# Will this change to a Trainium2 kernel pass its check?

The kernel runs 3 model parts in a row (internvit, dcn, santa) on the 8 cores of one Trainium2 chip. It is written with Tile and Bass and kept as a source tree under src/, which a build step joins into one file. The check builds it, runs it in the instruction-level simulator with the race detector on, and compares the outputs with a reference. The source before the change passes.

## The change

~~~diff
--- a/src/common/exchange.py
+++ b/src/common/exchange.py
@@ -12,8 +12,8 @@
         sem = self._sem()
         return sem, self.cc.remote_dma_broadcast_einops(out, mine, remote_sem=sem, repeat=pattern)
     def gather_shared(self, shared, out, mine):
-        self.landed(self.gather(shared[:, :, :], mine, "R p c -> S R p c"), shared[:, :, :])
-        self.tc.nc.sync.dma_start(out=out, in_=shared.rearrange("r p c -> p r c"))
+        self.landed(self.gather(shared[:, :, :], mine, "R p c -> S p R c"), shared[:, :, :])
+        self.tc.nc.sync.dma_start(out=out, in_=shared.rearrange("p r c -> p (r c)"))
     def swap(self, out, mine, pattern):
         sem = self._sem()
         return sem, self.cc.remote_dma_broadcast_einops(out, mine, remote_sem=sem, rearrange=pattern)
--- a/src/internvit/enter.py
+++ b/src/internvit/enter.py
@@ -16,14 +16,14 @@
         proj.scale_weights(col)
         proj.constants(pp[1][:, 1, :], col)
         warm(k, pp[2][:, 1, :], 12)
-        for b in range(8):
-            norm.scale(b)
-            norm.turn(b)
-            if b == 4:
-                xa = [norm.out[i] for i in range(4)]
-                f.pe.wait(proj.const, col)
-                heads = proj.heads(1, 0, pp[1][:, 0, :], xa)
-        proj.spread(1, 0, pp[1][:, 0, :], heads)
+        for b in range(9):
+            if b < 8:
+                norm.scale(b)
+            if b:
+                norm.turn(b - 1)
+        xa = [norm.out[i] for i in range(4)]
+        f.pe.wait(proj.const, col)
+        proj.spread(1, 0, pp[1][:, 0, :], proj.heads(1, 0, pp[1][:, 0, :], xa))
         xb = [norm.out[i] for i in range(4, 8)]
         proj.spread(0, 0, pp[1][:, 1, :], proj.heads(0, 0, pp[1][:, 1, :], xa))
         f.pe.wait(*proj.done[1, 0])
--- a/src/internvit/feed.py
+++ b/src/internvit/feed.py
@@ -19,10 +19,10 @@
         for i in range(4):
             ins = nc.scalar.activation(self.m.hid[:, 4 * g + i, :], self.banks[g][:, i, :], ACT.Gelu_apprx_tanh, bias=self.k.late.col(cfg.N + "b_up", 4 * g + i))
         self.out[g] = f.act.tick(ins)
-def down(k, f, m, pair, hid):
+def down(k, f, m, pair, hid, blocks=range(16)):
     nc = k.nc
     out = pair[:].rearrange("p b (m q) -> p (b m) q", m=4)
-    for j in range(16):
+    for j in blocks:
         w = k.stream.view(f"down{j // 4}")
         if hid:
             f.pe.wait(hid[j // 4])
--- a/src/internvit/ln1.py
+++ b/src/internvit/ln1.py
@@ -1,7 +1,7 @@
 import concourse.bass as bass
 from src.internvit import config as cfg
 from src.common.types import ACT, ALU, LOG_EXP, P
-DVE_COPIES = (3, 5)
+DVE_COPIES = (3, 6)
 def statistics(k, v):
     nc, ins, c = k.nc, k.ins, k.c
     with k.flows.section("vit_statistics") as f:
--- a/src/internvit/mlp.py
+++ b/src/internvit/mlp.py
@@ -1,7 +1,6 @@
 from src.internvit import config as cfg
 from src.internvit.feed import Up, down
 from src.internvit.norm2 import Half
-from src.common.pe import warm
 from src.common.types import ALU, GELU, wide
 def first(k, v, m):
     nc, pp = k.nc, k.arena.pp
@@ -30,8 +29,9 @@
         f.finish(b.varied, m.xhB, m.sqB, m.rsB, k.c.ones)
         f.finish(b.carried, m.rsB, m.cB, m.x2B, v.xb, m.db)
         f.finish(up.out[3], pp[0], pp[1])
-        share(k, f, m, "A", pp[2], down(k, f, m, pp[2], up.out), b.carried)
+        share(k, f, m, "A", pp[2], down(k, f, m, pp[2], up.out), b.carried, 0)
 def second_up(k, m, beside, fold):
+    pp = k.arena.pp
     with k.flows.section("vit_up_b") as f:
         beside(f)
         up = Up(k, f, m, "B")
@@ -39,19 +39,16 @@
             up.part(g)
             up.gelu(g)
         fold(f)
-        warm(k, k.arena.pp[2][:, 0, :], 40)
-        f.pool.wait(up.done[3])
-        add(k, f, m, "A")
-        m0 = up.done[3]
-        f.finish(m0, m.hB, *(k.stream.slot(f"up{j}") for j in range(4)))
-        f.finish(up.out[3], m.hid, k.late.cols, k.arena.pp[0], k.arena.pp[1])
-        f.end(k.arena.pp[2], k.c.ones, lanes=("pe",))
+        d = down(k, f, m, pp[3], up.out, range(8))
+        f.finish(d, m.hid, pp[3], *(k.stream.slot(f"down{j}") for j in range(2)))
+        f.finish(up.done[3], m.hB, *(k.stream.slot(f"up{j}") for j in range(4)))
+        f.finish(up.out[3], k.late.cols, pp[0], pp[1])
 def second_down(k, m):
     with k.flows.section("vit_down_b") as f:
-        done = down(k, f, m, k.arena.pp[3], None)
+        done = down(k, f, m, k.arena.pp[3], None, range(8, 16))
         k.stream.issue(f, "sd3", done)
-        share(k, f, m, "B", k.arena.pp[3], done, None)
-def share(k, f, m, h, pair, done, carried):
+        share(k, f, m, "B", k.arena.pp[3], done, None, 2)
+def share(k, f, m, h, pair, done, carried, first):
     nc = k.nc
     out = pair[:].rearrange("p b (m q) -> p (b m) q", m=4)
     ls = wide(k.late.block(cfg.N + "ls_m", cfg.KB), cfg.OWN)
@@ -62,11 +59,9 @@
     f.dve.wait(t)
     o = f.dve.tick(nc.vector.tensor_add(c[:], c[:], x2[:]))
     f.finish(o, c, x2, pair, k.late.cols)
-    f.finish(done, m.hid, *(k.stream.slot(f"down{j}") for j in range(4)))
-def add(k, f, m, h):
-    c, g, y = (getattr(m, n + h) for n in ("c", "g", "y0"))
-    f.finish(f.pool.tick(k.nc.gpsimd.tensor_tensor(y[:], c[:], g[:], ALU.add)), c, g, y)
-def total(k, m):
-    with k.flows.section("vit_total_b") as f:
-        add(k, f, m, "B")
+    f.finish(done, m.hid, *(k.stream.slot(f"down{j}") for j in range(first, 4)))
+def total(k, m, h):
+    with k.flows.section("vit_total_" + h) as f:
+        c, g, y = (getattr(m, n + h) for n in ("c", "g", "y0"))
+        f.finish(f.pool.tick(k.nc.gpsimd.tensor_tensor(y[:], c[:], g[:], ALU.add)), c, g, y)
 
--- a/src/santa/mlp.py
+++ b/src/santa/mlp.py
@@ -1,14 +1,16 @@
 from src.santa.down import down
 from src.santa.up import Norm, spread, up
+from src.common.pe import warm
 def run(k, s):
     nc, pp = k.nc, k.arena.pp
     with k.flows.section("santa_mlp") as f:
         rows = spread(k, f, s, pp[2])
+        warm(k, pp[2][:, 1, :], 16)
         norm = Norm(k, f, s, rows)
         hid = up(k, f, s, norm, [pp[i // 2][:, i % 2, :].rearrange("p (m q) -> p m q", m=2) for i in range(4)])
         f.sp.wait(norm.h[3])
         z, last = down(k, f, s, hid, [pp[2 + i // 2][:, i % 2, :] for i in range(4)])
-        f.finish(hid[-1], pp[0], pp[1], s.tt, s.mr, s.mv, s.rs, s.yall, s.st3all, k.tail.cols, k.c.eps5)
+        f.finish(hid[-1], pp[0], pp[1], s.tt, s.mr, s.mv, s.rs, s.yall, s.st3all, k.tail.cols, k.c.eps5, k.c.ones)
         f.finish(last[0], pp[2], pp[3])
         f.finish(last[1], pp[2], pp[3])
         f.finish(z, s.hid, s.h, k.c.identf, *(k.stream.slot(f"s{n}{j}") for n in "ud" for j in range(4)))
--- a/src/schedule.py
+++ b/src/schedule.py
@@ -26,7 +26,7 @@
     more += [(s, over("rows2", splan.ROWS_Y1, 8, 2)), (s, over("rows3", splan.ROWS_Y2, 10))]
     for layer, tensors in more:
         vars(layer).update(vars(tensors))
-    d.shared = {n + h: k.nc.dram_tensor(f"all_{n}{h}", [8, P, 512], BF16, addr_space="Shared") for n, h in (("h1", "A"), ("x1", "B"), ("h1", "B"))}
+    d.shared = {n + h: k.nc.dram_tensor(f"all_{n}{h}", [P, 8, 512], BF16, addr_space="Shared") for n in ("x1", "h1") for h in "AB"}
     k.early = Pack(k, vit.EARLY, v.pk0, v.cols0, v.cols0b)
     k.late = Pack(k, vit.LATE, v.pk1, v.cols1, v.cols1b)
     k.tail = Pack(k, dcn.COLUMNS + santa.COLUMNS, d.pk2, d.cols2)
@@ -46,7 +46,7 @@
         rows(o[0:P, :].rearrange("p (r c) -> p r c", r=8), s.every2[:])
         rows(o[P:192, :].rearrange("p (r c) -> p r c", r=8), s.every3[0:64])
 def arrivals(v, m, d, s):
-    return [v.mrall, v.gotA, v.gotB, *(getattr(m, n + h) for n in "hg" for h in "AB"), d.yT, d.x1allA, *d.shared.values(), d.stallA, d.stallB, d.h2allA, d.h2allB, s.st3all, s.yall, s.every0, s.every1, s.got0, s.got1, s.every2, s.every3]
+    return [v.mrall, v.gotA, v.gotB, *(getattr(m, n + h) for n in "hg" for h in "AB"), d.yT, *d.shared.values(), d.stallA, d.stallB, d.h2allA, d.h2allB, s.st3all, s.yall, s.every0, s.every1, s.got0, s.got1, s.every2, s.every3]
 def pair(line, out, mine):
     line.landed(line.to_sibling(out, mine), out)
 def run(k):
@@ -64,15 +64,17 @@
         vmlp.first(k, v, m)
         pair(line, m.hB[:, 1], m.hB[:, 0])
         pair(line, m.gA[:], m.sA[:])
+        vmlp.total(k, m, "A")
+        line.landed(line.gather(d.yT[:], m.y0A[:], "R p k j -> S p R k j"), d.yT[:])
         vmlp.second_up(k, m, lambda f: weights.load_rows(k, f, d, (s.bd, santa.N + "b_down")), lambda f: weights.fold(k, f))
-        line.landed(line.gather(d.yT[:], m.y0A[:], "R p k j -> S p R k j"), d.yT[:])
+        cross0.run(k, d)
+        for h in "AB":
+            for n in ("x1", "h1"):
+                t, src = getattr(d, f"{n}all{h}"), getattr(d, ("x1h" if n == "x1" else n) + h)
+                line.gather_shared(d.shared[n + h], t[:].rearrange("p r m c -> p (r m c)"), src[:].rearrange("p m c -> p (m c)"))
         vmlp.second_down(k, m)
         pair(line, m.gB[:], m.sB[:])
-        cross0.run(k, d)
-        line.landed(line.gather(d.x1allA[:], d.x1hA[:], "R p m c -> S p R m c"), d.x1allA[:])
-        for n, src, t in (("h1A", d.h1A, d.h1allA), ("x1B", d.x1hB, d.x1allB), ("h1B", d.h1B, d.h1allB)):
-            line.gather_shared(d.shared[n], t[:].rearrange("p r m c -> p r (m c)"), src[:].rearrange("p m c -> p (m c)"))
-        vmlp.total(k, m)
+        vmlp.total(k, m, "B")
         cross1.run(k, d)
         for h in "AB":
             for n, pattern in (("stall", "R p b c -> S p R b c"), ("h2all", "R p c -> S p R c")):
~~~

## Review

The diff adds warm(k, pp[2][:, 1, :], 16) in src/santa/mlp.py between spread(k, f, s, pp[2]) and Norm, both imported from src/santa/up.py. Which part of pp[2] does spread write, what does it return, and who reads those rows after the new warm call?

~~~text
$ cat -n src/santa/up.py | sed -n '1,60p'
1	from src.santa import config as cfg
2	from src.common.types import ACT, ALU, GELU, P
3	def spread(k, f, s, bank):
4	    nc, c = k.nc, k.c
5	    for b in range(3):
6	        ins = nc.vector.bn_aggr(s.mv[:, b, :], s.st3all[:, :, b, :])
7	    m = f.dve.tick(ins)
8	    f.act.wait(m)
9	    r = f.act.tick(nc.scalar.activation(s.rs[:], s.mv[:, :, 1], ACT.Ln, bias=c.eps5[:]))
10	    f.act.wait(r)
11	    r = f.act.tick(nc.scalar.activation(s.rs[:], s.rs[:], ACT.Exp, scale=-0.5))
12	    nc.scalar.preload_act_table_set(GELU)
13	    f.pe.wait(m, r)
14	    for i in range(2):
15	        for b in range(3):
16	            col = s.mv[:, b, 0:1] if i == 0 else s.rs[:, b : b + 1]
17	            ins = nc.tensor.matmul(bank[:, i, 64 * b : 64 * b + 64], col.broadcast_to([P, P]), c.identf[:, 1::2], start=b == 0, stop=b == 2, skip_group_check=True)
18	    m = f.pe.tick(ins)
19	    f.dve.wait(m)
20	    return f.dve.tick(nc.vector.tensor_copy(s.mr[:], bank[:, :, 0:192]))
21	class Norm:
22	    def __init__(self, k, f, s, spread):
23	        self.k, self.f, self.s, self.spread, self.h = k, f, s, spread, {}
24	    def block(self, j):
25	        k, f, s, nc = self.k, self.f, self.s, self.k.nc
26	        t = s.tt[:, j % 4, :]
27	        f.dve.wait(self.spread, self.h.get(j - 4))
28	        m = f.dve.tick(nc.vector.tensor_tensor(t, s.yall[:, j // 2, j % 2, :], s.mr[:, 0, :], ALU.subtract))
29	        f.dve.wait(m)
30	        m = f.dve.tick(nc.vector.tensor_tensor(t, t, s.mr[:, 1, :], ALU.mult))
31	        f.act.wait(m)
32	        self.h[j] = f.act.tick(nc.scalar.activation(s.h[:, j, :], t, ACT.Identity, bias=k.tail.col(cfg.N + "b_m", j), scale=k.tail.col(cfg.N + "g_m", j)))
33	def up(k, f, s, norm, banks):
34	    nc = k.nc
35	    w = [k.stream.view(f"su{j}") for j in range(4)]
36	    def mul(m, j):
37	        return nc.tensor.matmul(banks[m // 2][:, m % 2, 0:192], w[j // 4][:, j % 4, m * P : (m + 1) * P], s.h[:, j, :], start=j == 0 and m % 2 == 0, stop=j == 15, skip_group_check=True)
38	    for j in range(12):
39	        norm.block(j)
40	        f.pe.wait(norm.h[j])
41	        for m in range(8):
42	            mul(m, j)
43	    for j in range(12, 16):
44	        norm.block(j)
45	    out = []
46	    for bank in range(4):
47	        for m in (2 * bank, 2 * bank + 1):
48	            for j in range(12, 16):
49	                f.pe.wait(norm.h[j])
50	                ins = mul(m, j)
51	        f.act.wait(f.pe.tick(ins))
52	        for m in (2 * bank, 2 * bank + 1):
53	            out.append(f.act.tick(nc.scalar.activation(s.hid[:, m, :], banks[bank][:, m % 2, 0:192], ACT.Gelu_apprx_tanh, bias=k.tail.col(cfg.N + "b_up", m))))
54	    return out
~~~

spread (src/santa/up.py:14-20) writes columns 0:192 of both halves on PE, and DVE at line 20 copies bank[:, :, 0:192] to s.mr; Norm.block reads s.mr. No PE wait on that copy stands in these lines before warm. src/santa/mlp.py imports warm from src.common.pe: which columns of the half does it write, and does it wait?

~~~text
$ cat -n src/common/pe.py | sed -n '1,60p'
1	from src.common.types import P
2	def warm(k, bank, n):
3	    for _ in range(n):
4	        k.nc.tensor.matmul(bank[:, 0:P], k.c.ones[:], k.c.ones[:], start=True, stop=True)
~~~

warm writes columns 0:P of its half on PE with no wait, so it overlaps the columns 0:192 that DVE copies at src/santa/up.py:20. The diff takes pp from k.arena in src/santa/mlp.py. Does src/common/arena.py place pp as PSUM pairs where half 1 is that same memory?

~~~text
$ cat -n src/common/arena.py | sed -n '1,60p'
1	from types import SimpleNamespace
2	from concourse import mybir
3	from src.common.types import BF16, F32, P
4	SLOTS, SLOT_BYTES = 15, 8192
5	CONST_BYTES = 1536
6	LATE_SLOTS, LATE_AT = 4, 8192
7	RING_AT = 0
8	CONST_AT = RING_AT + SLOTS * SLOT_BYTES
9	WORK_AT = CONST_AT + CONST_BYTES
10	WORK_BYTES = 86 * 1024
11	TOTAL = WORK_AT + WORK_BYTES
12	SIZE = {F32: 4, BF16: 2}
13	class Arena:
14	    def __init__(self, nc, stack):
15	        self.nc = nc
16	        base = -(-nc.sbuf_base // 32) * 32
17	        stack.enter_context(nc.sbuf_tensor("arena", [P, TOTAL + 32], mybir.dt.uint8))
18	        assert base + TOTAL <= nc.sbuf_usable_end
19	        self.base = base
20	        self.ring = [self._at(f"ring{i}", [SLOT_BYTES // 2], BF16, RING_AT + i * SLOT_BYTES) for i in range(SLOTS)]
21	        self.ring += [self._at(f"ring{SLOTS + i}", [SLOT_BYTES // 2], BF16, WORK_AT + LATE_AT + i * SLOT_BYTES) for i in range(LATE_SLOTS)]
22	        self.pp = [nc.alloc_psum_tensor(f"pp{i}", [P, 2, 512], F32) for i in range(4)]
23	    def over_slots(self, layer, places, slot, n=1):
24	        return self.place(layer, places, RING_AT + slot * SLOT_BYTES, n * SLOT_BYTES)
25	    def _at(self, name, free, dtype, offset):
26	        return self.nc.alloc_sbuf_tensor_at(name, [P, *free], dtype, offset=self.base + offset)
27	    def place(self, layer, places, area=WORK_AT, limit=WORK_BYTES):
28	        out = SimpleNamespace()
29	        for name, (free, dtype, offset) in places.items():
30	            size = SIZE[dtype]
31	            for n in free:
32	                size *= n
33	            assert offset % 32 == 0 and offset + size <= limit, (layer, name, offset, size)
34	            setattr(out, name, self._at(f"{layer}_{name}", free, dtype, area + offset))
35	        return out
~~~

src/common/arena.py:22 makes each pp an alloc_psum_tensor of [P, 2, 512] F32, so warm at columns 0:128 of half 1 shares bytes with the copy's 0:192. The sections of the diff come from k.flows.section: which file defines section, wait, tick and finish, and who else uses warm?

~~~text
$ grep -rnE 'def (section|wait|tick|finish|end|landed|_sem|gather|issue)\b|class |warm\(|ORDER|order' src
src/internvit/norm2.py:4:class Half:
src/internvit/norm2.py:40:    def finish(self):
src/internvit/feed.py:3:class Up:
src/internvit/mlp.py:42:        warm(k, k.arena.pp[2][:, 0, :], 40)
src/internvit/half_b.py:35:        warm(k, pp[3][:, 0, :], 24)
src/internvit/enter.py:18:        warm(k, pp[2][:, 1, :], 12)
src/internvit/attend.py:6:class Attend:
src/internvit/qkv.py:3:class Project:
src/internvit/ln1.py:45:class Norm1:
src/dcn/finish.py:64:        warm(k, pp[0][:, 0, :], 8)
src/common/params.py:2:class Pack:
src/common/arena.py:13:class Arena:
src/common/flow.py:4:class Lane:
src/common/flow.py:7:    def tick(self, ins):
src/common/flow.py:11:    def wait(self, *marks):
src/common/flow.py:16:class Flow:
src/common/flow.py:25:    def finish(self, mark, *tensors):
src/common/flow.py:27:    def end(self, *tensors, lanes=ENGINES):
src/common/flow.py:31:class Flows:
src/common/flow.py:38:    def section(self, name):
src/common/stream.py:1:class Stream:
src/common/stream.py:19:    def issue(self, flow, upto, credit=None):
src/common/exchange.py:5:class Line:
src/common/exchange.py:8:    def _sem(self):
src/common/exchange.py:11:    def gather(self, out, mine, pattern):
src/common/exchange.py:38:    def landed(self, arrival, *tiles):
src/common/exchange.py:40:class Exchange:
src/common/pe.py:2:def warm(k, bank, n):
src/common/kernel.py:6:class Kernel:
src/santa/up.py:21:class Norm:
src/build.py:43:class Module:
src/build.py:112:            self.edit(n.lineno, line.index(n.name.encode(), line.index(b"class " if isinstance(n, ast.ClassDef) else b"def ", n.col_offset) + 4), n.name, self.prefix + n.name)
src/build.py:179:    order, begun = [], set()
src/build.py:185:            if x not in begun and (x in m.strong or not any(needs(x, y, set()) for y in begun - set(order))):
src/build.py:187:        order.append(name)
src/build.py:193:    for name in order:
src/build.py:202:    print(f"{target.name}: {len(order)} modules, {len(out)} lines")
~~~

The definitions stand in src/common/flow.py: Lane with tick and wait, Flow with finish and end, Flows with section; warm has other users, in half_b.py, enter.py and dcn/finish.py. Does flow.py order PE after a DVE tick within a section without an explicit wait, and what do finish and end register between sections?

~~~text
$ cat -n src/common/flow.py | sed -n '1,80p'
1	from contextlib import contextmanager
2	ENGINES = ("pe", "act", "dve", "pool", "sp")
3	SETS = 3
4	class Lane:
5	    def __init__(self, eng, sem, section):
6	        self.eng, self.sem, self.section, self.n, self.seen = eng, sem, section, 0, {}
7	    def tick(self, ins):
8	        ins.then_inc(self.sem, 1)
9	        self.n += 1
10	        return (self.sem, self.n, self.section)
11	    def wait(self, *marks):
12	        for mark in marks:
13	            if mark is not None and mark[2] == self.section and self.seen.get(id(mark[0]), 0) < mark[1]:
14	                self.seen[id(mark[0])] = mark[1]
15	                self.eng.wait_ge(mark[0], mark[1])
16	class Flow:
17	    def __init__(self, done, lanes, section):
18	        self.done, self.lanes, self.section, self.loads = done, lanes, section, {}
19	        for name, lane in lanes.items():
20	            setattr(self, name, lane)
21	    def load(self, lane, sem, out, in_):
22	        lane.eng.dma_start(out=out, in_=in_).then_inc(sem, 16)
23	        self.loads[sem] = self.loads.get(sem, 0) + 16
24	        return (sem, self.loads[sem], self.section)
25	    def finish(self, mark, *tensors):
26	        self.done.setdefault(mark[:2], []).extend(t[:] for t in tensors)
27	    def end(self, *tensors, lanes=ENGINES):
28	        for name in lanes:
29	            if self.lanes[name].n:
30	                self.finish((self.lanes[name].sem, self.lanes[name].n), *tensors)
31	class Flows:
32	    def __init__(self, tc):
33	        nc = tc.nc
34	        self.tc, self.count = tc, 0
35	        self.engines = dict(pe=nc.tensor, act=nc.scalar, dve=nc.vector, pool=nc.gpsimd, sp=nc.sync)
36	        self.sems = [{e: tc.alloc_semaphore(f"{e}{i}") for e in ENGINES} for i in range(SETS)]
37	    @contextmanager
38	    def section(self, name):
39	        sems = self.sems[self.count % SETS]
40	        self.count += 1
41	        done = {}
42	        flow = Flow(done, {e: Lane(self.engines[e], sems[e], self.count) for e in ENGINES}, self.count)
43	        with self.tc.tile_critical(name=name, done=done):
44	            yield flow
45	            for lane in flow.lanes.values():
46	                if lane.n:
47	                    done.setdefault((lane.sem, lane.n), [])
48	            for sem, n in flow.loads.items():
49	                done.setdefault((sem, n), [])
~~~

flow.py shows wait only where a line asks, inside tile_critical; done maps marks to tensors. So no line read orders warm after the copy at src/santa/up.py:20. The diff also leaves partial sums of down in pp[3] across cross0.run: which lines of src/dcn use pp, in cross0 or elsewhere?

~~~text
$ grep -rnE 'pp\[[0-3i2 ]|arena\.pp|banks\[|start=' src/dcn
src/dcn/rows.py:3:    nc, pp = k.nc, k.arena.pp
src/dcn/rows.py:4:    banks = [pp[1][:, i, :].bitcast(BF16) for i in range(2)]
src/dcn/rows.py:7:        bank = banks[b % 2]
src/dcn/rows.py:20:    f.finish(free[0], vm.y0r, y0a, pp[1])
src/dcn/rows.py:21:    f.finish(free[1], y0a, pp[1])
src/dcn/cross0.py:8:            ins = k.nc.tensor.matmul(bank[:, m, :], w[:, j, m * P : (m + 1) * P], rhs(j), start=j == 0, stop=j == n - 1)
src/dcn/cross0.py:13:    nc, pp = k.nc, k.arena.pp
src/dcn/cross0.py:15:        const = weights.columns(k, f, d, pp[0][:, 0, :].bitcast(BF16))
src/dcn/cross0.py:37:        f.finish(hm, pp[0], pp[1], pp[2], d.own, d.bc0, d.bb, d.bn, d.bd3, d.pk2, d.cols2, k.c.ident)
src/dcn/finish.py:33:    nc, pp = k.nc, k.arena.pp
src/dcn/finish.py:40:            bank = pp[0 if b < 2 else 3][:, i, 0:256]
src/dcn/finish.py:42:                ins = nc.tensor.matmul(bank, h2all[:, j, i * P : (i + 1) * P], w3[:, j, :], start=j == 0, stop=j == 7)
src/dcn/finish.py:47:        turn = [pp[2][:, 0, 256 * i : 256 * i + 128].bitcast(BF16).rearrange("p (m q) -> p m q", m=2) for i in range(2)]
src/dcn/finish.py:48:        turn.append(pp[2][:, 1, 0:128].bitcast(BF16).rearrange("p (m q) -> p m q", m=2))
src/dcn/finish.py:59:        f.finish(ym, d.y1T, pp[2])
src/dcn/finish.py:61:        f.finish(out[3], d.y1, pp[0], pp[3], d.gn, d.bb, k.c.eps5, *(getattr(d, n + h) for n in ("xp", "stall", "mv", "rs") for h in "AB"))
src/dcn/finish.py:64:        warm(k, pp[0][:, 0, :], 8)
src/dcn/finish.py:65:        f.end(pp[0], k.c.ones, lanes=("pe",))
src/dcn/cross1.py:5:    nc, pp = k.nc, k.arena.pp
src/dcn/cross1.py:11:            z1 = pp[0][:, i, :].rearrange("p (m q) -> p m q", m=2)
src/dcn/cross1.py:19:            z2, turn = pp[1][:, i, 0:256], pp[2][:, i, :].rearrange("p (b c) -> p b c", b=2)
src/dcn/cross1.py:27:                ins = nc.tensor.matmul(z2, w2[:, j, :], h1all[:, j // 2, j % 2, :], start=j == 0, stop=j == 15)
src/dcn/cross1.py:41:        f.finish(pm, pp[0], pp[1], pp[2], d.own, d.cols2)
~~~

The src/dcn list puts cross0 in pp[0], pp[1], pp[2] (cross0.py:37) and no pp[3] there, so the partial sums in pp[3] appear untouched by it. src/schedule.py is the file of the moved cross0.run, gather_shared and second_down: which sections surround the moved ones?

~~~text
$ cat -n src/schedule.py | sed -n '12,91p'
12	from src.internvit.attend import Attend
13	from src.santa import config as santa
14	from src.santa import mlp as smlp
15	from src.santa import plan as splan
16	from src.santa.down import reduce
17	def setup(k):
18	    sem, ins = k.tc.alloc_semaphore, k.ins
19	    k.sems = SimpleNamespace(x=[sem(f"x{i}") for i in range(8)], own=[sem(f"own{i}") for i in range(2)], w=[sem(f"w{i}") for i in range(3)], early=sem("early"), late=sem("late"), tail=sem("tail"))
20	    consts.make(k)
21	    k.stream.plan(vit.loads(ins) + dcn.loads(ins) + santa.loads(ins), [*range(19), 0, 1, 6])
22	    place, over = k.arena.place, k.arena.over_slots
23	    v, m, d, s = place("vit", vplan.ENTER), place("mlp", vplan.MLP), place("dcn", dplan.PLACES), place("santa", splan.PLACES)
24	    more = [(d, place("dcn2", dplan.LATER)), (d, over("dcn3", dplan.OVER_UP, 2, 4)), (d, over("dcn4", dplan.OVER_C0, 10))]
25	    more += [(s, over("santa2", splan.OVER_UP, 2, 4)), (s, over("rows0", splan.ROWS_Y0A, 11)), (s, over("rows1", splan.ROWS_Y0B, 7))]
26	    more += [(s, over("rows2", splan.ROWS_Y1, 8, 2)), (s, over("rows3", splan.ROWS_Y2, 10))]
27	    for layer, tensors in more:
28	        vars(layer).update(vars(tensors))
29	    d.shared = {n + h: k.nc.dram_tensor(f"all_{n}{h}", [8, P, 512], BF16, addr_space="Shared") for n, h in (("h1", "A"), ("x1", "B"), ("h1", "B"))}
30	    k.early = Pack(k, vit.EARLY, v.pk0, v.cols0, v.cols0b)
31	    k.late = Pack(k, vit.LATE, v.pk1, v.cols1, v.cols1b)
32	    k.tail = Pack(k, dcn.COLUMNS + santa.COLUMNS, d.pk2, d.cols2)
33	    k.pid, k.spid = k.nc.vector.partition_id(), k.nc.sync.partition_id()
34	    return v, m, d, s
35	def store(k, s, i):
36	    o = k.outs[i]
37	    rows = lambda out, in_: k.nc.sync.dma_start(out=out, in_=in_, cond=k.spid == 0)
38	    if i == 0:
39	        rows(o[0:512, :].rearrange("(b p) c -> p b c", p=P), s.y0a[:])
40	        for h in range(2):
41	            rows(o[512:1024, 512 * h : 512 * h + 512].rearrange("(r q) c -> q r c", r=8), s.every0[64 * h : 64 * h + 64])
42	    elif i == 1:
43	        for b in range(4):
44	            rows(o.rearrange("(b p) (r c) -> b p r c", p=P, r=8)[b], s.every1[:, :, b, :])
45	    else:
46	        rows(o[0:P, :].rearrange("p (r c) -> p r c", r=8), s.every2[:])
47	        rows(o[P:192, :].rearrange("p (r c) -> p r c", r=8), s.every3[0:64])
48	def arrivals(v, m, d, s):
49	    return [v.mrall, v.gotA, v.gotB, *(getattr(m, n + h) for n in "hg" for h in "AB"), d.yT, d.x1allA, *d.shared.values(), d.stallA, d.stallB, d.h2allA, d.h2allB, s.st3all, s.yall, s.every0, s.every1, s.got0, s.got1, s.every2, s.every3]
50	def pair(line, out, mine):
51	    line.landed(line.to_sibling(out, mine), out)
52	def run(k):
53	    v, m, d, s = setup(k)
54	    pp, tiles = k.arena.pp, arrivals(v, m, d, s)
55	    att = Attend(k, v, (pp[0], pp[3]), [pp[2][:, i, :] for i in range(2)], [pp[1][:, i, :] for i in range(2)])
56	    with k.x.line(len(tiles), [t[tuple(slice(None) for _ in t.shape)] for t in tiles]) as line:
57	        ln1.statistics(k, v)
58	        line.landed(line.gather(v.mrall[:], v.mr[:], "R p c -> S p R c"), v.mrall[:])
59	        enter.run(k, v, att)
60	        line.landed(enter.to_owners(line, v.mixa, v.gotA), v.gotA[:])
61	        half_b.run(k, v, m, att)
62	        line.landed(enter.to_owners(line, v.mixb, v.gotB), v.gotB[:])
63	        pair(line, m.hA[:, 1], m.hA[:, 0])
64	        vmlp.first(k, v, m)
65	        pair(line, m.hB[:, 1], m.hB[:, 0])
66	        pair(line, m.gA[:], m.sA[:])
67	        vmlp.second_up(k, m, lambda f: weights.load_rows(k, f, d, (s.bd, santa.N + "b_down")), lambda f: weights.fold(k, f))
68	        line.landed(line.gather(d.yT[:], m.y0A[:], "R p k j -> S p R k j"), d.yT[:])
69	        vmlp.second_down(k, m)
70	        pair(line, m.gB[:], m.sB[:])
71	        cross0.run(k, d)
72	        line.landed(line.gather(d.x1allA[:], d.x1hA[:], "R p m c -> S p R m c"), d.x1allA[:])
73	        for n, src, t in (("h1A", d.h1A, d.h1allA), ("x1B", d.x1hB, d.x1allB), ("h1B", d.h1B, d.h1allB)):
74	            line.gather_shared(d.shared[n], t[:].rearrange("p r m c -> p r (m c)"), src[:].rearrange("p m c -> p (m c)"))
75	        vmlp.total(k, m)
76	        cross1.run(k, d)
77	        for h in "AB":
78	            for n, pattern in (("stall", "R p b c -> S p R b c"), ("h2all", "R p c -> S p R c")):
79	                t, src = getattr(d, n + h), getattr(d, n[:2] + h)
80	                line.landed(line.gather(t[:], src[:], pattern), t[:])
81	        finish.run(k, d, m, s)
82	        line.landed(line.gather(s.st3all[:], d.st3[:], "R p b c -> S p R b c"), s.st3all[:])
83	        line.landed(line.gather(s.yall[:], d.y1T[:], "R p m t -> S p R m t"), s.yall[:])
84	        line.to_first(lambda r: s.every0[:, r], m.y0r[:], s.every0)
85	        line.to_first(lambda r: s.every1[:, r], d.y1[:], s.every1)
86	        smlp.run(k, s)
87	        store(k, s, 0)
88	        store(k, s, 1)
89	        line.landed(line.swap(s.got0[:], s.part0[:], "R p s t -> s p R t"), s.got0[:])
90	        line.landed(line.swap(s.got1[:], s.part1[:], "R p s t -> s p R t"), s.got1[:])
91	        reduce(k, s, d)
~~~

The diff moves k.stream.issue(f, "sd3", done) in second_down behind cross0.run: how does src/common/stream.py assign slots and order issues, and can an earlier section now wait for a load that is issued after it?

~~~text
$ cat -n src/common/stream.py | sed -n '1,60p'
1	class Stream:
2	    def __init__(self, tc, arena):
3	        self.arena = arena
4	        self.sems = [tc.alloc_semaphore(f"slot_{i}") for i in range(len(arena.ring))]
5	        self.keys, self.loads, self.slots, self.marks = [], {}, {}, {}
6	        self.next = 0
7	    def plan(self, loads, slots):
8	        for (key, parts), slot in zip(loads, slots, strict=True):
9	            self.keys.append(key)
10	            self.loads[key], self.slots[key] = parts, slot
11	    def slot(self, key):
12	        return self.arena.ring[self.slots[key]]
13	    def view(self, key, part=0):
14	        at = 0
15	        for i, (_, (a, b)) in enumerate(self.loads[key]):
16	            if i == part:
17	                return self.slot(key)[:, at : at + a * b].rearrange("p (a b) -> p a b", a=a)
18	            at += a * b
19	    def issue(self, flow, upto, credit=None):
20	        flow.sp.wait(credit)
21	        last = self.keys.index(upto)
22	        while self.next <= last:
23	            key = self.keys[self.next]
24	            for part, (src, _) in enumerate(self.loads[key]):
25	                self.marks[key] = flow.load(flow.sp, self.sems[self.slots[key]], self.view(key, part), src)
26	            flow.finish(self.marks[key], self.slot(key))
27	            self.next += 1
28	    def ready(self, lane, key):
29	        lane.wait(self.marks[key])
~~~

stream.py:19-27 shows that issue loads in plan order, with sp waiting for the credit; ready (28-29) calls wait on the lane it is given with a load's mark, which by flow.py:13 acts only on a mark of the same section; schedule.py:54-76 shows the old order. In those lines no earlier section waits on sd3. The diff regroups scale and turn in enter.py and alters DVE_COPIES in src/internvit/ln1.py: do Norm1.scale and turn keep their waits and banks when scale(b) precedes turn(b - 1)?

~~~text
$ cat -n src/internvit/ln1.py | sed -n '40,95p'
40	    f.dve.tick(k.nc.vector.tensor_copy(v.mrs[:], v.mrall[:]))
41	    there = (f.dve.sem, f.dve.n, f.dve.section)
42	    f.sp.wait(there)
43	    v.loaded = [f.load(f.sp, k.sems.x[b], v.xs[:, b, :], k.ins[cfg.N + "x"][b * P : (b + 1) * P, :]) for b in range(8)]
44	    f.dve.wait(there)
45	class Norm1:
46	    def __init__(self, k, f, v, banks):
47	        self.k, self.f, self.v, self.banks = k, f, v, banks
48	        self.scaled, self.turned, self.out = {}, {}, {}
49	    def scale(self, b):
50	        f, v, nc = self.f, self.v, self.k.nc
51	        f.dve.wait(v.loaded[b], self.turned.get(b - 3))
52	        self.scaled[b] = f.dve.tick(nc.vector.tensor_scalar(v.xn[:, b % 3, :], v.xs[:, b, :], v.mrs[:, b, 0:1], v.mrs[:, b, 1:2], ALU.subtract, ALU.mult))
53	    def turn(self, b):
54	        f, v, nc, k = self.f, self.v, self.k.nc, self.k
55	        n = len(self.banks)
56	        bank = self.banks[b % n]
57	        f.pe.wait(self.scaled[b], self.out.get(b - n))
58	        for j in range(cfg.KB):
59	            ins = nc.tensor.matmul(bank[:, j, :], v.xn[:, b % 3, j * P : (j + 1) * P], k.c.ident[:], start=True, stop=True)
60	        self.turned[b] = f.pe.tick(ins)
61	        lane, copy = (f.dve, nc.vector.tensor_copy) if b in DVE_COPIES else (f.act, nc.scalar.copy)
62	        lane.wait(self.turned[b])
63	        self.out[b] = lane.tick(copy(v.xnT[:, :, b * P : (b + 1) * P], bank))
~~~

ln1.py:49-63: scale(b) waits on turned[b - 3], already issued in the new loop, and turn(b - 1) on scaled[b - 1] and out[b - 1 - n], so buffer and bank waits stay. Next, the diff's gather_shared in src/common/exchange.py: how are semaphores given to arrivals, now that x1A also goes through shared memory, and what orders landing before the copy?

~~~text
$ cat -n src/common/exchange.py | sed -n '1,60p'
1	from contextlib import contextmanager
2	from concourse import mybir
3	from concourse.replica_groups import get_cc_xor_peer_info, get_hbm_peer
4	from src.common.types import CORES, GROUPS
5	class Line:
6	    def __init__(self, tc, cc):
7	        self.tc, self.cc, self.used = tc, cc, 0
8	    def _sem(self):
9	        self.used += 1
10	        return self.cc.sems[self.used - 1]
11	    def gather(self, out, mine, pattern):
12	        sem = self._sem()
13	        return sem, self.cc.remote_dma_broadcast_einops(out, mine, remote_sem=sem, repeat=pattern)
14	    def gather_shared(self, shared, out, mine):
15	        self.landed(self.gather(shared[:, :, :], mine, "R p c -> S R p c"), shared[:, :, :])
16	        self.tc.nc.sync.dma_start(out=out, in_=shared.rearrange("r p c -> p r c"))
17	    def swap(self, out, mine, pattern):
18	        sem = self._sem()
19	        return sem, self.cc.remote_dma_broadcast_einops(out, mine, remote_sem=sem, rearrange=pattern)
20	    def to_sibling(self, out, mine):
21	        sem = self._sem()
22	        for arm in self.tc.SwitchCoreId([mybir.EngineType.Pool], n=128):
23	            peer = get_hbm_peer(arm.pa)
24	            self.cc.remote_dma(out, mine, remote_sem=sem, pid=peer.peer_pid, routing_id=peer.peer_routing_id, dma_engine_mask=peer.peer_dma_mask)
25	        return sem, 16
26	    def to_first(self, slot, mine, every):
27	        sem = self._sem()
28	        route = lambda core, rank, node: get_cc_xor_peer_info(core, rank, node_id_4=node)
29	        total = sum(bin(route(r, r, 0).peer_dma_mask).count("1") for r in range(1, CORES))
30	        self.tc.nc.sync.dma_start(out=slot(0), in_=mine)
31	        for arm in self.tc.SwitchCoreId([mybir.EngineType.Pool], n=128):
32	            rank = arm.logical % CORES
33	            if rank:
34	                to = route(arm.logical, rank, arm.node_id_4)
35	                self.cc.remote_dma(slot(rank), mine, remote_sem=sem, pid=to.peer_pid, routing_id=to.peer_routing_id, dma_engine_mask=to.peer_dma_mask)
36	            else:
37	                self.cc.wait_inc(sem, total, acquire=[every[:]])
38	    def landed(self, arrival, *tiles):
39	        self.cc.wait_inc(arrival[0], arrival[1], acquire=list(tiles))
40	class Exchange:
41	    def __init__(self, k):
42	        self.k = k
43	    @contextmanager
44	    def line(self, n, outs):
45	        with self.k.tc.collective(replica_groups=GROUPS, sems=n, shared_outs=outs) as cc:
46	            yield Line(self.k.tc, cc)
~~~

exchange.py:8-16 hands one semaphore to each arrival in order; arrivals drops x1allA and gains shared x1A, so the count stays, and landed acquires the tile before the copy. Next, the diff splits down in src/internvit/feed.py over two sections: where do accumulation start and stop fall in range(8) and range(8, 16), and which mark is returned?

~~~text
$ cat -n src/internvit/feed.py | sed -n '1,36p'
1	from src.internvit import config as cfg
2	from src.common.types import ACT, P
3	class Up:
4	    def __init__(self, k, f, m, half):
5	        self.k, self.f, self.m, self.done, self.out = k, f, m, {}, {}
6	        self.h = getattr(m, "h" + half)
7	        self.banks = [k.arena.pp[g // 2][:, g % 2, :].rearrange("p (m q) -> p m q", m=4) for g in range(4)]
8	    def part(self, g):
9	        k, f, nc = self.k, self.f, self.k.nc
10	        w = [k.stream.view(f"up{g // 2 * 2 + i}") for i in range(2)]
11	        for i in range(4):
12	            c = (g % 2 * 4 + i) * P
13	            for j in range(cfg.KB):
14	                ins = nc.tensor.matmul(self.banks[g][:, i, :], w[j // 4][:, j % 4, c : c + P], self.h[:, :, j, :], start=j == 0, stop=j == cfg.KB - 1)
15	        self.done[g] = f.pe.tick(ins)
16	    def gelu(self, g):
17	        f, nc = self.f, self.k.nc
18	        f.act.wait(self.done[g])
19	        for i in range(4):
20	            ins = nc.scalar.activation(self.m.hid[:, 4 * g + i, :], self.banks[g][:, i, :], ACT.Gelu_apprx_tanh, bias=self.k.late.col(cfg.N + "b_up", 4 * g + i))
21	        self.out[g] = f.act.tick(ins)
22	def down(k, f, m, pair, hid):
23	    nc = k.nc
24	    out = pair[:].rearrange("p b (m q) -> p (b m) q", m=4)
25	    for j in range(16):
26	        w = k.stream.view(f"down{j // 4}")
27	        if hid:
28	            f.pe.wait(hid[j // 4])
29	        for i in range(8):
30	            ins = nc.tensor.matmul(out[:, i, :], w[:, j % 4, i * P : (i + 1) * P], m.hid[:, j, :], start=j == 0 and i % 4 == 0, stop=j == 15, skip_group_check=True)
31	    return f.pe.tick(ins)
~~~

feed.py:24-31 starts the banks at j == 0, stops at j == 15 and returns a PE tick. For blocks 0 to 7 that tick covers hid[0] and hid[1], while the diff moves m.hid from up.out[3] to d. What do the docs say of tile_critical, done and ordering inside a section?

~~~text
$ grep -rnE 'tile_critical|race detector|detect_race|race_detect' docs
(library or docs, not printed)
~~~

The docs matches, in 02-tile.md line 118 and 02-psum.md lines 189 and 206, showed that Tile puts no waits of its own between the instructions of a tile_critical body, and that unordered accesses of two engines to the same PSUM bank and the same 32-partition quadrant are reported. Does the check report the warm matmuls of src/santa/mlp.py against the DVE copy at src/santa/up.py:20?

## Verdict

1. The change reorders sections, splits down of half B, routes x1A through shared DRAM, regroups scale and turn, and puts 16 warm matmuls after spread in santa_mlp.
2. Heaviest risk: spread writes both halves of pp[2] on PE, ticks, and DVE copies bank[:, :, 0:192] (src/santa/up.py:14-20). Before, the next PE work was up, in pp[0] and pp[1], behind norm.h[0], which follows the copy. Now warm writes columns 0:128 of half 1 (src/common/pe.py:4) with no wait; flow.py:11-15 waits only on request, and by 02-tile.md:118 Tile puts none of its own between the instructions of a critical section. Copy and overwrite are unordered: the race detector should fire.
3. Scale and turn: turned[b - 3] and out[b - n] are still waited for (ln1.py:51, 57); closed there. The later heads were not traced in qkv.py: open.
4. Partial sums: cross0.py:37 names pp[0] to pp[2], and feed.py:30 starts at j == 0 and stops at j == 15; closed for pp[3].
5. m.hid is now finished at d, which waits for hid[0] and hid[1], not the later gelu parts; cross0's use of pp[0] and pp[1] likely covers this, but it stays open.
6. Arrivals: one tile out, one in, so the semaphore count holds (exchange.py:8-10); landed precedes the copy.
7. Slots: sd3 loads wait for done (stream.py:20); cross0's tiles against late slots were not read: open.
8. Verdict: the unordered PSUM bank access.

Forecast: data race.

## The check

~~~text
tile_stack_internvit_dcn_santa.py: 34 modules, 1340 lines
E   concourse.bass_interp.WorkerRaceCondition: Worker process crashed during simulation: 1 (exit code 1), 2 (exit code 1), 3 (exit code 1), 4 (exit code 1), 5 (exit code 1), 6 (exit code 1), 7 (exit code 1), 8 (exit code 1)
E   Worker 1 raised bass_rust.PsumBankConflict: PSUM bank conflict (core 0): DVE READ(pp2) and the earlier PE WRITE(pp2) both use PSUM bank 5, partitions 0-31, and nothing orders them: the earlier instruction is PE instruction #1313 and engine DVE is only synchronized with PE instructions through #1308. Two engines may not access one 2048-byte PSUM bank within the same 32-partition quadrant at the same time, reads included and whether or not their bytes overlap (here partitions 0-127 on PE and 0-127 on DVE): the bank is one single-ported RAM per partition and the hardware does not arbitrate. On trn2 the NEFF runs to completion and NRT reports TRAINIUM_NC_ERROR_TYPE_PSUM_COLLISION (NRT_EXEC_COMPLETED_WITH_ERR, code 1004), a colliding read can return corrupted data and a colliding Activation or DVE write is mostly dropped; measured for every pairing of a PE write, an Activation read or write and a DVE read or write in one block, clean across quadrants and across banks. Order the two with a semaphore wait, or put them on different banks. (neuron-cc's scheduler fences such pairs, in a pa
E   Prior Instruction I-3120 :  PE Matmult out=[dt.float32@pp2_set+512:[[1024, 128], [1, 128]]] in=[dt.bfloat16@timed_kernel/const_ones_117_set:[[128, 128], [1, 128]], dt.bfloat16@timed_kernel/const_ones_117_set:[[128, 128], [1, 128]]] start_tensor_calc=True stop_tensor_calc=True tile_size=(128, 128) tile_position=(0, 0)  layer=timed_kernel
E   Current Instruction I-3115 : DVE TensorCopy wait:S[act2]>=45 out=[dt.float32@timed_kernel/santa2_mr_235_set:[[384, 128], [1, 384]]] in=[dt.float32@pp2_set:[[1024, 128], [512, 2], [1, 192]]]  update:S[dve0]++1 layer=timed_kernel
E   Prior WRITE AP: PhysicalAccessPattern(ap=[[1024, 128], [1, 128]], offset=512, dtype=dt.float32, dynamic_ap_info=None, memref='pp2', memsetref='pp2_set', shape_register=None, bass_ap=None)
E   Current READ AP: PhysicalAccessPattern(ap=[[1024, 128], [512, 2], [1, 192]], offset=0, dtype=dt.float32, dynamic_ap_info=None, memref='pp2', memsetref='pp2_set', shape_register=None, bass_ap=None)
E   Prior Instruction Traceback:
E     File "test_sim_stack_internvit_dcn_santa.py", line 1161, in test_tile_stack_internvit_dcn_santa
E       _rtest()
E     File "test_sim_stack_internvit_dcn_santa.py", line 867, in test_tile_stack_internvit_dcn_santa
E       _ret = tile_stack_internvit_dcn_santa_kernel(tc, ins, outs)
E     File "src/main.py:23, in tile_stack_internvit_dcn_santa_kernel
E       schedule__run(k)
E     File "src/schedule.py:88, in schedule__run
E       santa_mlp__run(k, s)
E     File "src/santa/mlp.py:8, in santa_mlp__run
E       common_pe__warm(k, pp[2][:, 1, :], 16)
E     File "src/common/pe.py:4, in common_pe__warm
E       k.nc.tensor.matmul(bank[:, 0:common_types__P], k.c.ones[:], k.c.ones[:], start=True, stop=True)
E   Current Instruction Traceback:
E     File "test_sim_stack_internvit_dcn_santa.py", line 1161, in test_tile_stack_internvit_dcn_santa
E       _rtest()
E     File "test_sim_stack_internvit_dcn_santa.py", line 867, in test_tile_stack_internvit_dcn_santa
E       _ret = tile_stack_internvit_dcn_santa_kernel(tc, ins, outs)
E     File "src/main.py:23, in tile_stack_internvit_dcn_santa_kernel
E       schedule__run(k)
E     File "src/schedule.py:88, in schedule__run
E       santa_mlp__run(k, s)
E     File "src/santa/mlp.py:7, in santa_mlp__run
E       rows = santa_up__spread(k, f, s, pp[2])
E     File "src/santa/up.py:20, in santa_up__spread
E       return f.dve.tick(nc.vector.tensor_copy(s.mr[:], bank[:, :, 0:192]))
E   (The other workers' errors are in this exception's `raised`, and on stderr.)
1 failed
~~~

## Finding the cause

The message answers yes: the DVE copy of src/santa/up.py:20 and the warm matmuls into pp[2] half 1 meet in one PSUM bank with no order. The santa_mlp hunk hands pp[2] and pp[3] to down from src/santa/down.py. Does down start each bank of pp[3] afresh on PE, and do its readers wait for PE, so that warm may write pp[3] earlier?

~~~text
$ cat -n src/santa/down.py | sed -n '1,60p'
1	from src.common.types import P
2	def down(k, f, s, hid, banks):
3	    nc, free, marks = k.nc, {}, {}
4	    w = [k.stream.view(f"sd{j}") for j in range(4)]
5	    for n in range(16):
6	        i, core = n // 8, n % 8
7	        m, bank = 2 * core + i, banks[n % 4][:, 0:192]
8	        f.pe.wait(free.get(n - 4))
9	        for j in range(8):
10	            f.pe.wait(hid[j])
11	            ins = nc.tensor.matmul(bank, w[j // 2][:, j % 2, m * P : (m + 1) * P], s.hid[:, j, :], start=j == 0, stop=j == 7)
12	        z = f.pe.tick(ins)
13	        part = (s.part0, s.part1)[i]
14	        lane = (f.dve, f.act)[n % 2]
15	        lane.wait(z)
16	        copy = nc.vector.tensor_copy if n % 2 == 0 else nc.scalar.copy
17	        free[n] = lane.tick(copy(part[:, core, :], bank))
18	        if core >= 6:
19	            f.finish(free[n], part)
20	    return z, (free[14], free[15])
21	def reduce(k, s, d):
22	    nc, pp = k.nc, k.arena.pp
23	    with k.flows.section("santa_reduce") as f:
24	        for b, (n, y2) in enumerate(((128, s.y2a), (64, s.y2b))):
25	            t, bank = slice(b * P, b * P + n), pp[b]
26	            for i, got in enumerate((s.got0, s.got1)):
27	                o = bank[:n, i, 0:P]
28	                for r in range(8):
29	                    nc.tensor.matmul(o, got[:, r, t], k.c.ident[:], start=r == 0, stop=False)
30	                ins = nc.tensor.matmul(o, d.y1T[:, i, t], k.c.ident[:], start=False, stop=True)
31	            z = f.pe.tick(ins)
32	            f.dve.wait(z)
33	            m = f.dve.tick(nc.vector.tensor_add(y2[:n, :].rearrange("p (i c) -> p i c", i=2), bank[:n, :, 0:P], s.bd[:n, :].rearrange("p (i c) -> p i c", i=2)))
34	            f.finish(m, y2, bank)
35	        f.finish(m, s.bd)
36	        f.finish(z, s.got0, s.got1, d.y1T, k.c.ident)
~~~

Yes: src/santa/down.py:8-17 starts each bank at j == 0 on PE and its DVE or ACT copy waits for the PE tick z, which follows warm on the same engine. pp[3] half 1 is handed to down and not to spread or up in the santa_mlp hunk. Does the check pass with warm moved there?

The message is a PsumBankConflict on core 0: the DVE read of pp2 by tensor_copy at src/santa/up.py:20 and the PE write of pp2 at float offset 512 by warm, called at src/santa/mlp.py:8, share PSUM bank 5. PE ticks after the matmuls of spread; DVE waits for that tick and copies both halves, columns 0:192. PE does not wait for the copy, so the 16 warm matmuls that the change added follow at once into columns 0:128 of half 1, and Tile puts no wait of its own between the instructions of a tile_critical body. In pp[3], half 1, the next reader in the section is the copy in src/santa/down.py:15-17, which waits for a PE tick behind warm. spread uses pp[2], and up uses pp[0] and pp[1].

~~~diff
--- a/src/santa/mlp.py
+++ b/src/santa/mlp.py
@@ -5,7 +5,7 @@
     nc, pp = k.nc, k.arena.pp
     with k.flows.section("santa_mlp") as f:
         rows = spread(k, f, s, pp[2])
-        warm(k, pp[2][:, 1, :], 16)
+        warm(k, pp[3][:, 1, :], 16)
         norm = Norm(k, f, s, rows)
         hid = up(k, f, s, norm, [pp[i // 2][:, i % 2, :].rearrange("p (m q) -> p m q", m=2) for i in range(4)])
         f.sp.wait(norm.h[3])
~~~

The check likely passes: the bank conflict in pp2 is gone, the 16 warm matmuls stay without a new wait on PE, and down starts the bank in pp[3] afresh. The early finish of m.hid in second_up remains a smaller risk.

~~~text
tile_stack_internvit_dcn_santa.py: 34 modules, 1340 lines
Relative error of output 0 in the simulator: 2.823e-03
Relative error of output 1 in the simulator: 4.413e-03
Relative error of output 2 in the simulator: 5.022e-03
1 passed
~~~

## Why

In section santa_mlp, spread (src/santa/up.py:14-20) writes columns 0:192 of both halves of pp[2] on PE, and DVE, after waiting for PE's tick, copies them into s.mr. The change put 16 warm matmuls on PE right after spread, writing columns 0:128 of pp[2] half 1, with no PE wait on that copy. The run stopped with PsumBankConflict on bank 5, naming the copy and warm at src/santa/mlp.py:8. Moving warm to pp[3] half 1, the only edit of the last patch, made the check pass, which bears this out. In these runs, warm after spread in santa_mlp failed in the pp[2] half that the DVE copy still had to read, and held in pp[3] half 1, whose next copy in the section waits for a later PE tick.

Read before the verdict: src/santa/up.py:1-60, src/common/pe.py:1-60, src/common/arena.py:1-60, src/common/flow.py:1-80, src/schedule.py:12-91, src/common/stream.py:1-60, src/internvit/ln1.py:40-95, src/common/exchange.py:1-60, src/internvit/feed.py:1-36.
